# Will this change to a Trainium2 kernel pass its check?

The kernel runs 3 model parts in a row (dcn, ernie, nllbd) on the 8 cores of one Trainium2 chip. It is written with Tile and Bass and kept as a source tree under src/, which a build step joins into one file. The check builds it, runs it in the instruction-level simulator with the race detector on, and compares the outputs with a reference. The source before the change passes.

## The change

~~~diff
--- /dev/null
+++ b/src/common/warm.py
@@ -0,0 +1,6 @@
+from concourse import mybir
+def spin(k, bank, n):
+    ps = k.arena.bank(bank, (128, 256), mybir.dt.float32, name="spin")
+    for i in range(n):
+        k.nc.tensor.matmul(ps[:, :128], lhsT=k.ones[:], rhs=k.ident[:], start=True, stop=True)
+
--- a/src/schedule.py
+++ b/src/schedule.py
@@ -1,6 +1,6 @@
 from contextlib import ExitStack
 from concourse import mybir
-from src.common import consts, norms
+from src.common import consts, norms, warm
 from src.common.arena import Arena
 from src.common.exchange import Exchange
 from src.common.kernel import Kernel
@@ -66,6 +66,8 @@
         early, late = ernie_config.EARLY, ernie_config.LATE
         qkv.own(k)
         qkv.peer(k)
+        steps(k.memory)
+        k.stream.release("nllbd.memory")
         attention.values(k, 0)
         rest = other_work(k, late)
         fill = lambda gap: steps(rest, FILL.get(gap, 0))
@@ -74,22 +76,23 @@
         steps(rest)
         store(k, 1, k.done2, k.y1, slice(192, 768))
         k.exchange.finish()
-FILL = {"mo": 4, "x1": 2, "pp": 3, "over": 3}
-FILL |= {"norm a": 2, "m0": 2, "y0": 3, "norm c": 3, "softmax 1": 2, "m1": 4, "y1": 4, "norm m": 4, "hid": 6, "y2": 2}
+FILL = {"mo": 3, "x1": 2, "pp": 3, "over": 4, "norm a": 3, "softmax 0": 1, "m0": 3, "y0": 4}
+FILL |= {"norm c": 4, "softmax 1": 2, "m1": 5, "y1": 5, "norm m": 4, "y2": 2}
 def steps(work, n=None):
     for _ in work if n is None else range(n):
         if n is not None:
             next(work, None)
 def first_layer(k, me, other):
+    warm.spin(k, 7, 36)
     load.turn(k)
     ernie_tables.fetch(k, other, k.nc.scalar)
-    nllbd_tables.fetch(k, k.nc.scalar)
     k.tmp = k.new("dcn.tmp")
     k.dcn_vec.cast()
     k.dcn_vec.add("d3", "n", dcn_config.KT)
     cross.layer(k, 0, [0, 1])
     deep.first(k, 0, [2, 3])
     deep.first(k, 1, [4, 5])
+    nllbd_tables.fetch(k, k.nc.scalar)
     cross.layer(k, 1, [0, 1])
     ernie, nllbd = ernie_plan.loads(k.ins, me), nllbd_plan.loads(k.ins, me)
     memory.fetch(k, k.nc.sync)
@@ -102,8 +105,8 @@
     last.own()
     k.nllbd_vec.cast()
     nllbd_tables.mask(k)
-    steps(memory.run(k, [2, 3]))
-    k.stream.release("nllbd.memory")
+    k.memory = memory.run(k, [2, 3])
+    steps(k.memory, 8)
     ernie_tables.build(k, 6)
     norm.finish(k)
     last.peer()
~~~

## Review

The change adds a spin of matmuls on bank 7, moves nllbd_tables.fetch, and splits memory.run across two phases. Which order of steps does src/schedule.py set before the change?

~~~text
$ cat -n src/schedule.py | sed -n '1,80p'
1	from contextlib import ExitStack
2	from concourse import mybir
3	from src.common import consts, norms
4	from src.common.arena import Arena
5	from src.common.exchange import Exchange
6	from src.common.kernel import Kernel
7	from src.common.spmd import Core
8	from src.common.stream import CALM, SLOT, Stream
9	from src.dcn import config as dcn_config
10	from src.dcn import cross, deep, load, norm
11	from src.dcn import out as dcn_out
12	from src.dcn import plan as dcn_plan
13	from src.ernie import attention, mlp, oproj, qkv
14	from src.ernie import config as ernie_config
15	from src.ernie import out as ernie_out
16	from src.ernie import plan as ernie_plan
17	from src.ernie import tables as ernie_tables
18	from src.nllbd import config as nllbd_config
19	from src.nllbd import inputs, layer, memory
20	from src.nllbd import plan as nllbd_plan
21	from src.nllbd import tables as nllbd_tables
22	BF16 = mybir.dt.bfloat16
23	ET = mybir.EngineType
24	STAGES = [
25	    *("dcn.load", "dcn.c0", "dcn.d1", "dcn.c1", "dcn.d2", "dcn.d3", "ernie.qkv"),
26	    *("early.attn", "early.mlp", "nllbd.mem", "nllbd.run", "late.attn", "late.mlp"),
27	]
28	BESIDE = {
29	    "late.attn": {"early.attn", "early.mlp", "nllbd.mem", "nllbd.run"},
30	    "late.mlp": {"early.mlp", "nllbd.mem", "nllbd.run"},
31	}
32	RING = 27
33	def buffers():
34	    ring = [("ring", (128, RING * SLOT // 2), BF16, STAGES[0], STAGES[-1])]
35	    fixed = [(n, s, d, STAGES[0], STAGES[-1]) for n, s, d in consts.BUFFERS]
36	    return ring + fixed + dcn_plan.BUFFERS + ernie_plan.BUFFERS + nllbd_plan.BUFFERS
37	def shards():
38	    return dcn_config.shards() | ernie_config.shards() | nllbd_config.shards()
39	def run(tc, ins, outs):
40	    nc = tc.nc
41	    k = Kernel(tc, ins, outs)
42	    with ExitStack() as stack:
43	        k.arena = Arena(tc, STAGES, buffers(), BESIDE)
44	        k.arena.open(stack)
45	        k.y0 = nc.dram_tensor("y0_rank0", [1024, 1024], BF16)
46	        k.y1 = nc.dram_tensor("y1_rank0", [768, 1024], BF16)
47	        landing = dcn_plan.SHARED + ernie_plan.SHARED + nllbd_plan.SHARED
48	        for name in landing:
49	            k.new(name)
50	        shared = [k[n][:] for n in landing] + [k.y0[:, :], k.y1[:, :]]
51	        me, other = Core(nc.sync), Core(nc.scalar)
52	        load.vectors(k, nc.scalar)
53	        load.fetch(k, load.tiles(k), me, nc.sync)
54	        k.stream = Stream(tc, k.arena.sbuf_pool, k.arena.where["ring"], RING, nc.sync)
55	        dcn = dcn_plan.loads(ins, me)
56	        k.stream.follow(dcn[:6])
57	        k.stream.depth = CALM
58	        k.stream.follow(dcn[6:])
59	        consts.build(k)
60	        k.exchange = stack.enter_context(Exchange(tc, sems=48, shared=shared))
61	        norms.load_tables(k)
62	        stages(k, me, other)
63	def stages(k, me, other):
64	    with k.tc.manual_schedule(engines={ET.PE, ET.Activation, ET.DVE, ET.Pool, ET.SP}):
65	        first_layer(k, me, other)
66	        early, late = ernie_config.EARLY, ernie_config.LATE
67	        qkv.own(k)
68	        qkv.peer(k)
69	        attention.values(k, 0)
70	        rest = other_work(k, late)
71	        fill = lambda gap: steps(rest, FILL.get(gap, 0))
72	        front(k, early, fill)
73	        layer.run(k, [4, 5, 6, 7], fill, lambda: stored_early(k))
74	        steps(rest)
75	        store(k, 1, k.done2, k.y1, slice(192, 768))
76	        k.exchange.finish()
77	FILL = {"mo": 4, "x1": 2, "pp": 3, "over": 3}
78	FILL |= {"norm a": 2, "m0": 2, "y0": 3, "norm c": 3, "softmax 1": 2, "m1": 4, "y1": 4, "norm m": 4, "hid": 6, "y2": 2}
79	def steps(work, n=None):
80	    for _ in work if n is None else range(n):
~~~

The arena decides where bank 7 and the stage buffers lie. How does src/common/arena.py place buffers and hand out PSUM banks?

~~~text
$ cat -n src/common/arena.py | sed -n '1,80p'
1	from concourse import bass, mybir
2	LIMIT = 207 * 1024
3	BANKS = 8
4	BANK_BYTES = 2048
5	def _size(shape, dtype):
6	    n = mybir.dt.size(dtype)
7	    for d in shape[1:]:
8	        n *= d
9	    return -(-n // 64) * 64
10	class Arena:
11	    def __init__(self, tc, stages, buffers, beside):
12	        self.tc, self.where, self.specs, self.when = tc, {}, {}, {}
13	        place = {name: i for i, name in enumerate(stages)}
14	        for name, shape, dtype, first, last in buffers:
15	            assert name not in self.specs, name
16	            self.specs[name] = (shape, dtype)
17	            used = set(stages[place[first] : place[last] + 1])
18	            self.when[name] = used, used.union(*(beside.get(s, ()) for s in used))
19	        self._place()
20	    def _meet(self, a, b):
21	        (a, near_a), (b, near_b) = self.when[a], self.when[b]
22	        return bool(a & near_b or b & near_a)
23	    def _place(self):
24	        size = {n: _size(*spec) for n, spec in self.specs.items()}
25	        for name in sorted(size, key=lambda n: (-size[n], n)):
26	            at = 0
27	            for lo, hi in sorted((self.where[o], self.where[o] + size[o]) for o in self.where if self._meet(o, name)):
28	                if at + size[name] <= lo:
29	                    break
30	                at = max(at, hi)
31	            self.where[name] = at
32	        self.top = max(self.where[n] + size[n] for n in size)
33	        assert self.top <= LIMIT, f"SBUF plan needs {self.top} bytes per partition: {sorted((-s, n) for n, s in size.items())[:50]}"
34	    def open(self, stack):
35	        self.sbuf_pool = stack.enter_context(self.tc.tile_pool(name="arena", bufs=1))
36	        self.psum_pool = stack.enter_context(self.tc.tile_pool(name="banks", bufs=1, space=bass.MemoryType.PSUM))
37	    def sb(self, name):
38	        shape, dtype = self.specs[name]
39	        return self.sbuf_pool.tile(list(shape), dtype, name=name.replace(".", "_"), offset=self.where[name])
40	    def bank(self, index, shape, dtype=mybir.dt.float32, name="acc"):
41	        assert _size(shape, dtype) <= BANK_BYTES and index < BANKS, (index, shape)
42	        return self.psum_pool.tile(list(shape), dtype, name=name, offset=index * BANK_BYTES)
~~~

The split of memory.run depends on where the generator yields. What does src/nllbd/memory.py allocate and read, and in which order?

~~~text
$ cat -n src/nllbd/memory.py | sed -n '1,80p'
1	from concourse import mybir
2	from src.common import stream
3	from src.nllbd import config as c
4	from src.nllbd import proj
5	BF16 = mybir.dt.bfloat16
6	def fetch(k, engine):
7	    n = k.new("nllbd.mem.n")
8	    move = n[:], k.ins["nllbd_mem"].rearrange("(t p) f -> p t f", p=128)
9	    stream.fetch(k.tc, engine, k.tc.alloc_semaphore("nllbd_mem"), [move], [n])
10	def run(k, banks):
11	    nc, n, t = k.nc, k["nllbd.mem.n"], k.new("nllbd.mem.t")
12	    for i in range(c.KT):
13	        pt = k.arena.bank(banks[i % 2], (128, c.MEM_TILES, 128), BF16, name="turn")
14	        for j in range(c.MEM_TILES):
15	            nc.tensor.transpose(pt[:, j, :], n[:, j, i :: c.KT], k.ident[:])
16	        (nc.scalar.copy if i % 2 else nc.vector.tensor_copy)(t[:, i, :], pt[:].rearrange("p t n -> p (t n)"))
17	        yield
18	    proj.heads(k, proj.small(k, "ck"), t, "b_ck", k.new("nllbd.ck")[:], banks[0])
19	    yield
20	    proj.rows(k, proj.small(k, "cv"), t, c.MEM_TILES, "b_cv", k.new("nllbd.cv")[:], banks[1])
21	    yield
~~~

The lines show memory.run yielding after each of c.KT rounds of transposes, then after ck and after cv. Which stages does src/nllbd/plan.py give the memory tiles?

~~~text
$ cat -n src/nllbd/plan.py | sed -n '1,80p'
1	from concourse import mybir
2	from src.common.stream import Load, packed
3	from src.nllbd import config as c
4	F32, BF16 = mybir.dt.float32, mybir.dt.bfloat16
5	ALL = (128, c.KT, c.POS)
6	WIDE = (c.POS, 1024)
7	NORMS = ("g_a", "b_a", "g_c", "b_c", "g_m", "b_m")
8	OWN = ("b_q", "b_k", "b_cq", "b_ck", "b_up")
9	BIAS_ROWS = ("b_v", "b_cv", "b_o", "b_co", "b_down")
10	ROWS = 8 * len(NORMS) + 4 + 4
11	SMALL = {"memory": ("ck", "cv"), "small": ("q", "k", "v", "o", "cq", "co")}
12	MEM, RUN = "dcn.d3", "nllbd.run"
13	BUFFERS = [
14	    ("nllbd.vec.raw", (128, ROWS), BF16, "dcn.load", MEM),
15	    ("nllbd.vec.cols", (128, ROWS), F32, "dcn.load", RUN),
16	    ("nllbd.rows", (1, len(BIAS_ROWS), 128), BF16, "dcn.load", RUN),
17	    ("nllbd.tq", (c.POS, 1), F32, "dcn.load", MEM),
18	    ("nllbd.tk", (c.POS, c.POS), F32, "dcn.load", MEM),
19	    ("nllbd.mask", (c.POS, c.POS), BF16, "dcn.load", RUN),
20	    ("nllbd.mem.n", (128, c.MEM_TILES, 1024), BF16, "dcn.c1", MEM),
21	    ("nllbd.mem.t", (128, c.KT, c.MEM), BF16, MEM, MEM),
22	    ("nllbd.ck", (128, c.MEM), BF16, MEM, RUN),
23	    ("nllbd.cv", (128, c.MEM_TILES, c.OWN), BF16, MEM, RUN),
24	    ("nllbd.take", WIDE, BF16, "dcn.load", RUN),
25	    ("nllbd.x1", WIDE, F32, RUN, RUN),
26	    ("nllbd.x2", WIDE, F32, RUN, RUN),
27	    ("nllbd.xn", WIDE, BF16, RUN, RUN),
28	    ("nllbd.bn", (c.POS, 2, 6), F32, RUN, RUN),
29	    ("nllbd.mv", (c.POS, 4), F32, RUN, RUN),
30	    ("nllbd.h", ALL, BF16, RUN, RUN),
31	    ("nllbd.qk", (128, 2, c.POS), BF16, RUN, RUN),
32	    ("nllbd.v", (c.POS, 1, c.OWN), BF16, RUN, RUN),
33	    ("nllbd.p", (c.POS, 2, c.MEM), BF16, RUN, RUN),
34	    ("nllbd.pt", (128, 2, c.MEM_TILES, c.POS), BF16, RUN, RUN),
35	    ("nllbd.st", (c.POS, 4, 2), F32, RUN, RUN),
36	    ("nllbd.tops", (c.POS, 4, 2, 2), F32, RUN, RUN),
37	    ("nllbd.mix", (128, 2, c.POS), BF16, RUN, RUN),
38	    ("nllbd.y", (c.POS, 3, c.OWN), BF16, RUN, RUN),
39	    ("nllbd.hid", (128, 4 * c.POS), BF16, RUN, RUN),
40	    ("nllbd.out", WIDE, BF16, RUN, RUN),
41	]
42	LANDING = [
43	    *((f"nllbd.m{i}", ALL, BF16, "dcn.load", RUN) for i in range(2)),
44	    *((f"nllbd.y{i}", (c.POS, 8, c.OWN), BF16, "dcn.load", RUN) for i in range(3)),
45	    ("nllbd.hall", (128, 8, 4 * c.POS), BF16, "dcn.load", RUN),
46	]
47	BUFFERS += LANDING
48	SHARED = ["nllbd.take", *(name for name, *_ in LANDING)]
49	def loads(ins, core):
50	    w = {n: ins["nllbd_w_" + n] for names in (*SMALL.values(), ("up", "down")) for n in names}
51	    rows = {n: packed(a, c.KT) for n, a in w.items()}
52	    for n in ("o", "co"):
53	        rows[n] = w[n].rearrange("(k p) n -> p k n", p=128)
54	    rows["down"] = w["down"].rearrange("(r p b) n -> p r b n", r=8, b=4)
55	    def several(load):
56	        parts = [(lambda t, i=i: t[:, i], rows[n]) for i, n in enumerate(SMALL[load])]
57	        return Load("nllbd." + load, (len(parts), 8, 128), parts)
58	    up = Load("nllbd.up", (8, c.HIDDEN), [(lambda t: t[:], rows["up"])])
59	    down = Load("nllbd.down", (8, 4, 128), [(lambda t, r=r: t[:, r], rows["down"][:, r]) for r in range(8)])
60	    return [several("memory"), several("small"), up, down]
~~~

Which buffers and stages does src/ernie/plan.py set?

~~~text
$ cat -n src/ernie/plan.py | sed -n '1,80p'
1	from concourse import mybir
2	from src.common.stream import Load, halves, packed
3	from src.common.spmd import span
4	from src.ernie import config as c
5	F32, BF16 = mybir.dt.float32, mybir.dt.bfloat16
6	BOTH = (128, 2 * c.KT, c.TOK)
7	QKV, ATTN = "ernie.qkv", "late.attn"
8	BUFFERS = [
9	    ("ernie.vec.raw", (128, 16), BF16, "dcn.load", "dcn.d3"),
10	    ("ernie.vec.cols", (128, 16), F32, "dcn.load", "late.mlp"),
11	    ("ernie.tab.n", (c.TILE, 4, c.DIM // 2), BF16, "dcn.load", "dcn.d3"),
12	    ("ernie.tab.d", (c.TILE, 4, c.DIM), BF16, "dcn.load", "dcn.d3"),
13	    ("ernie.tab", (128, 2, c.TOK), BF16, "dcn.load", QKV),
14	    ("ernie.tabr", (128, 2, c.TOK), F32, QKV, QKV),
15	    ("ernie.turn", (128, 128), BF16, "dcn.load", QKV),
16	    ("ernie.tq", (128, 2), F32, "dcn.load", "dcn.d3"),
17	    ("ernie.tk", (128, 4, c.KEYS), F32, "dcn.load", "dcn.d3"),
18	    ("ernie.mask", (128, 2, 4, c.KEYS), BF16, "dcn.load", ATTN),
19	    ("ernie.sq", BOTH, BF16, QKV, QKV),
20	    ("ernie.r", (128, c.TOK), F32, QKV, QKV),
21	    ("ernie.gx", BOTH, BF16, QKV, QKV),
22	    ("ernie.kv", (128, 2, c.TOK), BF16, QKV, "late.mlp"),
23	    ("ernie.qs", (128, 2, 2, c.TOK), BF16, QKV, QKV),
24	    ("ernie.rope", (128, 2, 2, 2, c.TOK), BF16, QKV, QKV),
25	    ("ernie.kvall", (128, 4, 2, c.TOK), BF16, "dcn.load", ATTN),
26	    ("ernie.vt", (128, c.KEY_TILES, 4, c.KEYS), BF16, QKV, QKV),
27	    ("ernie.v", (128, c.KEY_TILES, c.DIM), BF16, QKV, ATTN),
28	    ("ernie.q", (128, c.UNITS, c.HEADS, c.ROWS), BF16, QKV, ATTN),
29	    ("ernie.st", (128, c.UNITS, 2), F32, QKV, ATTN),
30	    ("ernie.tops", (128, c.UNITS, 2, 2), F32, QKV, ATTN),
31	]
32	SHARED = ["ernie.kvall"]
33	def part_buffers(part):
34	    n, tiles, name = part.n, part.units[0] // 2 + 1, part.name
35	    block = (128, c.KT, n)
36	    attn, rest = name + ".attn", name + ".mlp"
37	    own = [
38	        ("p", (128, 3, tiles, 128), BF16, attn, attn),
39	        ("pt", (128, 2, tiles, 128), BF16, attn, attn),
40	        ("mo", (128, c.HEADS, n), BF16, attn, rest),
41	        ("x1", block, F32, rest, rest),
42	        ("x1o", block, BF16, rest, rest),
43	        ("gx", (128, 2 * c.KT, 2, n), BF16, rest, rest),
44	        ("sq", (128, 2 * c.KT, 2, n), BF16, rest, rest),
45	        ("r", (128, 2 * n), F32, rest, rest),
46	        ("act", (128, 2, 3, part.group, 2 * n), BF16, rest, rest),
47	        ("hid", (128, c.MT, 2 * n), BF16, rest, rest),
48	        ("part", (128, 2, 2, c.KT, n), BF16, rest, rest),
49	        ("yo", block, BF16, rest, rest),
50	        *((f"out{i}", (rows, c.HALF), BF16, rest, rest) for i, rows in enumerate(part.tiles)),
51	    ]
52	    landing = [("mp", (128, c.HEADS, n), BF16), ("x1p", (128, 3, c.KT, n), BF16), ("pp", (128, 4, c.KT, n), BF16)]
53	    own += [(s, shape, d, "dcn.load", rest) for s, shape, d in landing]
54	    return [(f"{name}.{s}", *spec) for s, *spec in own]
55	BUFFERS += part_buffers(c.EARLY) + part_buffers(c.LATE)
56	SHARED += [f"{p.name}.{s}" for p in (c.EARLY, c.LATE) for s in ("mp", "x1p", "pp")]
57	def loads(ins, core):
58	    w = {n: ins[f"ernie_w_{n}"] for n in ("q", "k", "v", "o", "gate", "up", "down")}
59	    own_first = list(enumerate(core.halves(c.HALF)))
60	    def rows(n, start):
61	        return packed(w[n][span(start, c.HALF), :], c.KT)
62	    kv = [(lambda t, h=h, i=i: t[:, h, i], rows(n, start)) for h, start in own_first for i, n in enumerate(("k", "v"))]
63	    out = [Load("ernie.kv", (2, 2, c.KT, c.DIM), kv), *halves("ernie.q", core, w["q"], c.HALF)]
64	    heads = [
65	        (lambda t, h=h: t[:, h * c.HEADS : (h + 1) * c.HEADS], w["o"][span(start, 1024), :].rearrange("(k p) n -> p k n", p=128))
66	        for h, start in enumerate(core.halves(1024))
67	    ]
68	    out.append(Load("ernie.o", (2 * c.HEADS, c.HALF), heads))
69	    for n in ("gate", "up"):
70	        parts = [(lambda t, h=h: t[:, h * c.KT : (h + 1) * c.KT], rows(n, start)) for h, start in own_first]
71	        out.append(Load("ernie." + n, (2 * c.KT, c.HIDDEN), parts))
72	    return out + [Load("ernie.down", (c.MT, 1024), [(lambda t: t[:], packed(w["down"], c.MT))])]
~~~

The ordering of k.memory with qkv depends on what the qkv functions take. Which banks, tiles and weights do qkv.own and qkv.peer use and release?

~~~text
$ cat -n src/ernie/qkv.py | sed -n '1,80p'
1	from concourse import mybir
2	from src.common import norms
3	from src.common.matmul import Accumulators, blocked, project
4	from src.ernie import config as c
5	F32 = mybir.dt.float32
6	ALU = mybir.AluOpType
7	KV, STAT, Q, ROT = 4, 5, (6, 7, 0, 1), (2, 3)
8	def own(k):
9	    k.new("ernie.gx"), k.new("ernie.sq")
10	    _scaled(k, 0, k["dcn.yo"][:, :, 64:])
11	    k.kv_acc = Accumulators(k, [KV], c.TOK, 2)
12	    k.q_acc = [Accumulators(k, [b], c.TOK, 2) for b in Q]
13	    _project(k, 0)
14	def _scaled(k, half, x):
15	    gx, sq = (k[n][:, half * c.KT : (half + 1) * c.KT, :] for n in ("ernie.gx", "ernie.sq"))
16	    norms.gain_and_square(k, x, gx, sq, lambda i: k.ernie_vec.col("g_a", half * c.KT + i))
17	def _project(k, half, kv=True, q=range(4)):
18	    first = half * c.KT
19	    how = dict(first=half == 0, last=half == 1)
20	    gx = k["ernie.gx"][:, first : first + c.KT]
21	    if kv:
22	        w = k.stream.get("ernie.kv")[:, half].rearrange("p m k c -> p k m c")
23	        project(k, k.kv_acc, range(2), [(w, 0, gx, c.KT)], **how)
24	    for g in q:
25	        w = blocked(k.stream.get(f"ernie.q.{half}")[:])
26	        project(k, k.q_acc[g], range(2), [(w, 0, gx, c.KT)], column=2 * g, **how)
27	def peer(k):
28	    nc = k.nc
29	    _scaled(k, 1, k["dcn.yp"][:])
30	    _project(k, 1, q=())
31	    r, tab = k.new("ernie.r"), k.new("ernie.tabr")
32	    ps = norms.column_sums(k, STAT, [k["ernie.sq"][:]], c.TOK)
33	    norms.rstd(k, r[:], ps[:], c.EPS, scale=1.0 / (2 * c.HALF))
34	    nc.vector.tensor_tensor(tab[:], k["ernie.tab"][:], norms.over(r[:], 2), op=ALU.mult)
35	    kv, copies, tmp = k.new("ernie.kv"), k.new("ernie.qs"), k.new("ernie.rope")
36	    nc.vector.tensor_tensor(kv[:, 1, :], k.kv_acc(1), r[:], op=ALU.mult)
37	    rope(k, kv[:, 0:1, :], k.kv_acc.tiles[0][:, 0:1, :], copies[:, 1, 0:1], tmp[:, 1, :, 0:1], ROT[1])
38	    k.stream.release("ernie.kv")
39	    kvall = k["ernie.kvall"]
40	    k.exchange.gather_half(lambda pair: kvall[:, pair], kv[:])
41	    q = k.new("ernie.q")
42	    for g in range(4):
43	        _project(k, 1, kv=False, q=(g,))
44	        out = q[:, :, 2 * g : 2 * g + 2, :].rearrange("p s h n -> p h s n")
45	        rope(k, out, k.q_acc[g].tiles[0][:], copies[:, g % 2], tmp[:, g % 2], ROT[g % 2])
46	    k.stream.release("ernie.q.0", "ernie.q.1")
47	def rope(k, out, raw, copy, tmp, bank):
48	    nc, tab, n = k.nc, k["ernie.tabr"], raw.shape[1]
49	    cos, sin = (norms.over(tab[:, i, :], n) for i in range(2))
50	    nc.scalar.copy(copy, raw)
51	    rot = k.arena.bank(bank, (128, n, c.TOK), F32, name="rot")
52	    for i in range(n):
53	        nc.tensor.matmul(rot[:, i, :], lhsT=k["ernie.turn"][:], rhs=copy[:, i, :], start=i == 0, stop=i == n - 1)
54	    a, b = tmp[:, 0], tmp[:, 1]
55	    nc.vector.tensor_tensor(a, raw, cos, op=ALU.mult)
56	    nc.vector.tensor_tensor(b, rot[:], sin, op=ALU.mult)
57	    if len(out.shape) == 4:
58	        a, b = (x.rearrange("p h (s n) -> p h s n", n=c.ROWS) for x in (a, b))
59	    nc.vector.tensor_tensor(out, a, b, op=ALU.add)
~~~

mem.t ends at dcn.d3 and ernie.gx, sq and others begin at ernie.qkv, so the two late projections may read an overwritten or blocked slot. What sizes does src/ernie/config.py give?

~~~text
$ cat -n src/ernie/config.py | sed -n '1,70p'
1	from dataclasses import dataclass
2	STRIDE = 4
3	TOK = 192
4	TILE = 96
5	HALF = 512
6	KT = HALF // 128
7	HEADS = 8
8	DIM = 128
9	ROWS = 16
10	UNITS = TOK // ROWS
11	KEYS = 32
12	KEY_TILES = TOK // KEYS
13	HIDDEN = 768
14	MT = HIDDEN // 128
15	SCALE = 0.088388348
16	EPS = 1e-6
17	NEG = -(2.0**30)
18	@dataclass(frozen=True)
19	class Part:
20	    name: str
21	    first: int
22	    n: int
23	    group: int
24	    tiles: tuple
25	    @property
26	    def span(self):
27	        return slice(self.first, self.first + self.n)
28	    @property
29	    def units(self):
30	        return list(reversed(range(self.first // ROWS, (self.first + self.n) // ROWS)))
31	EARLY = Part("early", 0, 48, 3, (48,))
32	LATE = Part("late", 48, 144, 1, (72, 72))
33	def shards():
34	    die = ("core_b", "hbm")
35	    out = {f"ernie_w_{n}": (None, "hbm") for n in ("q", "k", "v", "o")}
36	    out |= {f"ernie_w_{n}": (None, die) for n in ("gate", "up")}
37	    return out | {"ernie_w_down": (die, None)}
38	def rows_of(view, first, n, at):
39	    return view.rearrange("(n s) f -> n s f", s=STRIDE)[first : first + n, at, :].rearrange("n o f -> n (o f)")
~~~

The offset of nllbd.mem.t needs the sizes in the plan. What values do c.KT, MEM, MEM_TILES, POS, OWN and HIDDEN have in src/nllbd/config.py?

~~~text
$ cat -n src/nllbd/config.py | sed -n '1,50p'
1	POS = 96
2	PART = POS // 2
3	KT = 8
4	DIM = 64
5	HEADS = 2
6	OWN = HEADS * DIM
7	MEM = 384
8	MEM_TILES = MEM // 128
9	HIDDEN = 512
10	SCALE = 0.125
11	EPS = 1e-5
12	NEG = -(2.0**30)
13	ALL = ("core_a", "core_b", "hbm")
14	def shards():
15	    cols = (None, ALL)
16	    out = {f"nllbd_w_{n}": cols for n in ("q", "k", "v", "o", "cq", "ck", "cv", "co", "up", "down")}
17	    out |= {f"nllbd_b_{n}": (ALL,) for n in ("q", "k", "v", "o", "cq", "ck", "cv", "co", "up", "down")}
18	    return out
~~~

The late projections are calls of proj.small, heads and rows. Which tiles and banks does src/nllbd/proj.py read for them?

~~~text
$ cat -n src/nllbd/proj.py | sed -n '1,60p'
1	from concourse import mybir
2	from src.common.matmul import Accumulators, blocked, project
3	from src.nllbd import config as c
4	from src.nllbd import plan
5	F32 = mybir.dt.float32
6	ACT = mybir.ActivationFunctionType
7	ALU = mybir.AluOpType
8	def small(k, name):
9	    load = next(load for load, names in plan.SMALL.items() if name in names)
10	    return k.stream.get("nllbd." + load)[:, plan.SMALL[load].index(name)]
11	def heads(k, w, x, bias, out, bank):
12	    acc = Accumulators(k, [bank], x.shape[2], 1)
13	    project(k, acc, [0], [(blocked(w), 0, x, c.KT)])
14	    k.nc.scalar.activation(out, acc(0), ACT.Identity, bias=k.nllbd_vec.col(bias))
15	def rows(k, w, x, tiles, bias, out, bank):
16	    nc, blocks = k.nc, x.shape[1]
17	    n = x.shape[2] // tiles
18	    ps = k.arena.bank(bank, (n, tiles, c.OWN), F32, name="rows")
19	    row = k["nllbd.rows"][:, plan.BIAS_ROWS.index(bias), :]
20	    for t in range(tiles):
21	        nc.tensor.matmul(ps[:, t, :], lhsT=k.ones[0:1, :n], rhs=row, start=t == 0, stop=False)
22	        for i in range(blocks):
23	            stop = t == tiles - 1 and i == blocks - 1
24	            nc.tensor.matmul(ps[:, t, :], lhsT=x[:, i, t * n : (t + 1) * n], rhs=w[:, i, :], start=False, stop=stop)
25	    nc.scalar.copy(out, ps[:])
26	def output(k, step, w, x, bias, old, new, bank, fill):
27	    y, landed = k["nllbd.y"][:, step, :], k[f"nllbd.y{step}"]
28	    rows(k, w, x, 1, bias, y.rearrange("p (t n) -> p t n", t=1), bank)
29	    k.exchange.gather_all(landed[:], y)
30	    fill(f"y{step}")
31	    landed = landed[:].rearrange("p r n -> p (r n)")
32	    for cols in (slice(0, 512), slice(512, 1024)):
33	        k.nc.vector.tensor_tensor(new[:, cols], old[:, cols], landed[:, cols], op=ALU.add)
~~~

A tile at an overlapping offset may wait for the older tile or invalidate it. The rule for slots shared by explicit offset should stand in the pages on Tile. Which lines of docs speak of overlap, release or deadlock?

~~~text
$ grep -rnE 'overlap|deadlock|release|offset=' docs
(library or docs, not printed)
~~~

Config gives c.KT 8, so eight steps cover the transposes; the grep pointed to docs/trainium-docs/programming-models/02-tile.md lines 29 to 54. What does Tile do when an overlapping older tile is read after a newer one is written?

~~~text
$ cat -n docs/trainium-docs/programming-models/02-tile.md | sed -n '28,75p'
(library or docs, not printed)
~~~

02-tile.md says that the first write of an offset tile waits for the last use of earlier tiles on its bytes; the two late projections are such uses of nllbd.mem.t. Which engines write ernie.sq in gain_and_square and read it in column_sums?

~~~text
$ cat -n src/common/norms.py | sed -n '1,50p'
1	from concourse import mybir
2	ALU = mybir.AluOpType
3	ACT = mybir.ActivationFunctionType
4	TABLES = "natural_log_exp_and_others"
5	def load_tables(k):
6	    k.nc.scalar.preload_act_table_set(TABLES)
7	def rstd(k, out, var, eps, scale=1.0):
8	    k.nc.scalar.activation(out, var, ACT.Ln, bias=k.eps[eps][: out.shape[0], :], scale=scale)
9	    k.nc.scalar.activation(out, out, ACT.Exp, scale=-0.5)
10	def column_sums(k, bank, parts, width):
11	    ps = k.arena.bank(bank, (128, width), name="stat")
12	    blocks = [p[:, i, :] for p in parts for i in range(p.shape[1])]
13	    for i, x in enumerate(blocks):
14	        k.nc.tensor.matmul(ps[:], lhsT=k.ones[:], rhs=x, start=i == 0, stop=i == len(blocks) - 1)
15	    return ps
16	def gain_and_square(k, x, gx, sq, cols):
17	    for i in range(x.shape[1]):
18	        k.nc.vector.tensor_scalar(gx[:, i, :], x[:, i, :], cols(i), None, op0=ALU.mult)
19	    k.nc.vector.tensor_tensor(sq, x, x, op=ALU.mult)
20	def over(ap, n):
21	    return ap.rearrange("p (o w) -> p o w", o=1).broadcast_to([ap.shape[0], n, ap.shape[1]])
~~~

Line 64 of src/schedule.py puts five engines in a manual schedule. Which lines of docs say what order manual_schedule keeps?

~~~text
$ grep -rnE manual_schedule docs/trainium-docs/programming-models/02-tile.md
(library or docs, not printed)
~~~

DVE writes ernie.sq (norms.py line 19) and PE reads it (line 14), and listed engines keep the written order. The offsets follow from arena.py, the plans and the stages and buffers of src/schedule.py. Does the check stop on the wait cycle through nllbd.mem.t?

## Verdict

1. The change runs eight memory steps (c.KT = 8, the transposes) in first_layer and leaves the ck and cv projections until after qkv.peer. Before, they ended before qkv.own.
2. nllbd.mem.t is planned for dcn.d3 alone. Sorted by size: ring 0-110592, nllbd.hall to 116736, nllbd.mem.n to 122880, nllbd.mem.t 122880-129024.
3. Stage ernie.qkv: ernie.gx 116736-119808, ernie.q 125952-129024, ernie.rope 119808-122880, ernie.sq 122880-125952. So ernie.sq and ernie.q share bytes with nllbd.mem.t.
4. DVE writes ernie.sq in qkv.own (norms.py line 19). Tile holds that write until the last use of nllbd.mem.t, now the PE matmuls of proj.heads and proj.rows. On PE, column_sums of qkv.peer (line 14) stands ahead of them and reads ernie.sq. manual_schedule keeps that order: a cycle, which the build should refuse.
5. ernie.gx lies on nllbd.mem.n, whose readers, the transposes, still come first: closed.

Forecast: deadlock.

## The check

~~~text
tile_stack_dcn_ernie_nllbd.py: 38 modules, 1416 lines
E   concourse.bass_interp.DeadlockException: Deadlock detected!
E   Tile ernie_sq_2093 (needed by I-2098, InstTensorTensor from src/common/norms.py:19) is waiting for a slot of tag 'offset=122880 bytes=3072 bufs=1 align_bytes=32' of pool 'arena' (bufs=1); live tiles on the bytes of that tag's free slots: nllbd_mem_t_1830.
E   If tiles on the same bytes must be live at the same time, give one of them other bytes, for example with offset= or a larger ring window.
Core 0 deadlocked waiting for tile slot ernie_sq_2093 (space=SB, bytes=393216, tag=Some("offset=122880 bytes=3072 bufs=1 align_bytes=32_arena_95")) in I-2098
(cores stuck: [0]; every core's waits and its program are in check.log)
1 failed
~~~

## Finding the cause

The message names ernie_sq and nllbd_mem_t at offset 122880, as forecast. A longer stage for nllbd.mem.t looks like the cure, yet the fills change too. Which gap names does src use with fill?

~~~text
$ grep -rnE 'fill|yield|dcn\.out|stored\(' src
src/ernie/tables.py:43:    for at, fill, base in ((0, -1.0, -1), (1, 1.0, 0)):
src/ernie/tables.py:45:            out=view[:, :, at], in_=view[:, :, at], pattern=[[-2, 64]], compare_op=ALU.not_equal, fill=fill, base=base, channel_multiplier=1
src/ernie/mlp.py:15:            yield
src/ernie/mlp.py:18:        yield
src/ernie/mlp.py:33:            yield
src/ernie/mlp.py:40:    yield
src/ernie/attention.py:29:            yield
src/ernie/attention.py:31:        yield
src/ernie/oproj.py:14:                yield
src/ernie/oproj.py:23:    yield
src/nllbd/proj.py:26:def output(k, step, w, x, bias, old, new, bank, fill):
src/nllbd/proj.py:30:    fill(f"y{step}")
src/nllbd/layer.py:3:def run(k, banks, fill, halfway):
src/nllbd/layer.py:6:    fill("over")
src/nllbd/layer.py:7:    inputs.norm(k, x0, "a", banks[2:4], fill)
src/nllbd/layer.py:8:    attention.own(k, banks, fill)
src/nllbd/layer.py:9:    fill("m0")
src/nllbd/layer.py:10:    proj.output(k, 0, proj.small(k, "o"), k["nllbd.m0"], "b_o", x0, x1, banks[0], fill)
src/nllbd/layer.py:11:    inputs.norm(k, x1, "c", banks[2:4], fill)
src/nllbd/layer.py:12:    attention.cross(k, banks, fill)
src/nllbd/layer.py:13:    fill("m1")
src/nllbd/layer.py:15:    proj.output(k, 1, proj.small(k, "co"), k["nllbd.m1"], "b_co", x1, x2, banks[0], fill)
src/nllbd/layer.py:17:    inputs.norm(k, x2, "m", banks[2:4], fill)
src/nllbd/layer.py:19:    fill("hid")
src/nllbd/layer.py:20:    proj.output(k, 2, k.stream.get("nllbd.down")[:].rearrange("p r b n -> p (r b) n"), hidden, "b_down", x2, out, banks[1], fill)
src/nllbd/inputs.py:16:def norm(k, x, which, banks, fill):
src/nllbd/inputs.py:28:    fill("norm " + which)
src/nllbd/memory.py:17:        yield
src/nllbd/memory.py:19:    yield
src/nllbd/memory.py:21:    yield
src/nllbd/attention.py:6:def attend(k, q, keys, v, mask, step, banks, fill):
src/nllbd/attention.py:19:    fill(f"softmax {step}")
src/nllbd/attention.py:40:def own(k, banks, fill):
src/nllbd/attention.py:46:    attend(k, qk[:, 0, :], qk[:, 1, :], part, k["nllbd.mask"][:], 0, banks, fill)
src/nllbd/attention.py:47:def cross(k, banks, fill):
src/nllbd/attention.py:51:    attend(k, qk[:, 0, :], k["nllbd.ck"][:], part, None, 1, banks, fill)
src/schedule.py:73:        fill = lambda gap: steps(rest, FILL.get(gap, 0))
src/schedule.py:74:        front(k, early, fill)
src/schedule.py:75:        layer.run(k, [4, 5, 6, 7], fill, lambda: stored_early(k))
src/schedule.py:115:    yield from attention.Attention(k, part, [0, 1], [2], [3]).steps()
(59 lines in all)
~~~

The late steps come from other_work and run inside the fills, beside nllbd.run, which gets banks 4 to 7; BESIDE keeps the late.attn buffers off its bytes. What does src/ernie/attention.py yield, and which tiles does it open?

~~~text
$ cat -n src/ernie/attention.py | sed -n '1,75p'
1	from concourse import mybir
2	from src.common import softmax
3	from src.ernie import config as c
4	F32, BF16 = mybir.dt.float32, mybir.dt.bfloat16
5	def values(k, bank):
6	    pt = k.arena.bank(bank, (128, c.KEY_TILES, c.DIM), BF16, name="turn")
7	    vt = k.new("ernie.vt")
8	    k.nc.scalar.copy(vt[:], k["ernie.kvall"][:, :, 1, :].rearrange("p j (t n) -> p t j n", n=c.KEYS))
9	    for t in range(c.KEY_TILES):
10	        k.nc.tensor.transpose(pt[:, t, :], vt[:, t].rearrange("p j n -> p (j n)"), k.ident[:])
11	    k.nc.vector.tensor_copy(k.new("ernie.v")[:], pt[:])
12	    k.new("ernie.st"), k.new("ernie.tops")
13	class Attention:
14	    def __init__(self, k, part, scores, turned, mixed):
15	        self.k, self.part = k, part
16	        self.banks = scores, turned, mixed
17	        self.p, self.pt, self.mo = (k.new(f"{part.name}.{n}") for n in ("p", "pt", "mo"))
18	    def steps(self):
19	        units = list(enumerate(self.part.units))
20	        flight = []
21	        for unit in units + [None, None]:
22	            flight.append((*unit, self.exponents(*unit, self.scores(*unit))) if unit else None)
23	            oldest, middle, _ = ([None, None] + flight)[-3:]
24	            out = self.product(*oldest[:2]) if oldest else None
25	            if middle:
26	                self.flip(*middle)
27	            if oldest:
28	                self.keep(oldest[1], out)
29	            yield
30	        self.k.exchange.swap([(self.k[f"{self.part.name}.mp"][:], self.mo[:])])
31	        yield
32	    def scores(self, turn, s):
33	        k, nc, tiles = self.k, self.k.nc, s // 2 + 1
34	        keys = k["ernie.kvall"][:, :, 0, :].rearrange("p j (t n) -> p t j n", n=c.KEYS)
35	        rows = k["ernie.q"][:, s].rearrange("p h n -> p (h n)")
36	        banks, out = self.banks[0], []
37	        for first in range(0, tiles, 4):
38	            n = min(4, tiles - first)
39	            at = banks[(first // 4 if tiles > 4 else turn) % len(banks)]
40	            ps = k.arena.bank(at, (128, 4, 4, c.KEYS), F32, name="score")
41	            last = first + n == tiles
42	            nc.tensor.matmul(ps[:, :n], lhsT=rows, rhs=keys[:, first : first + n], start=True, stop=not last)
43	            if last:
44	                nc.tensor.matmul(ps[:, n - 1], lhsT=k.ident[:], rhs=k["ernie.mask"][:, s % 2], start=False, stop=True)
45	            out.append(ps[:, :n].rearrange("p t j n -> p (t j n)"))
46	        return out
47	    def exponents(self, turn, s, ps):
48	        p = self.p[:, turn % 3]
49	        out = [p[:, 4 * i : 4 * i + x.shape[1] // 128].rearrange("p t n -> p (t n)") for i, x in enumerate(ps)]
50	        softmax.exponents(self.k, ps, out, self.k["ernie.st"][:, s], self.k["ernie.tops"][:, s], c.SCALE)
51	        return out
52	    def flip(self, turn, s, p):
53	        k, turned, tiles = self.k, self.banks[1], s // 2 + 1
54	        softmax.normalize(k, p, k["ernie.st"][:, s], k["ernie.tops"][:, s])
55	        pt = k.arena.bank(turned[turn % len(turned)], (128, c.KEY_TILES, 128), BF16, name="turn")
56	        for t in range(tiles):
57	            k.nc.tensor.transpose(pt[:, t, :], self.p[:, turn % 3, t, :], k.ident[:])
58	        k.nc.scalar.copy(self.pt[:, turn % 2, :tiles], pt[:, :tiles])
59	    def product(self, turn, s):
60	        k, mixed, tiles = self.k, self.banks[2], s // 2 + 1
61	        out = k.arena.bank(mixed[turn % len(mixed)], (128, 128), F32, name="mix")
62	        for t in range(tiles):
63	            w = self.pt[:, turn % 2, t, :]
64	            k.nc.tensor.matmul(out[:], lhsT=k["ernie.v"][:, t, :], rhs=w, start=t == 0, stop=t == tiles - 1)
65	        return out
66	    def keep(self, s, out):
67	        at = s * c.ROWS - self.part.first
68	        mo = self.mo[:, :, at : at + c.ROWS]
69	        self.k.nc.vector.tensor_copy(mo, out[:].rearrange("p (h n) -> p h n", n=c.ROWS))
~~~

FILL's keys other than mo, x1 and pp match gap names printed in src/nllbd, and attention.py yields per unit with late banks 0 to 3. Does the kernel pass once the plan keeps nllbd.mem.t through ernie.qkv?

The build stops at ernie_sq_2093, whose first write (src/common/norms.py line 19, DVE) waits for nllbd_mem_t_1830 at offset 122880. The change leaves proj.heads and proj.rows of memory.run, which read nllbd.mem.t, until after qkv.peer, with steps(k.memory, 8) in first_layer and steps(k.memory) in stages. src/nllbd/plan.py still ends nllbd.mem.t at dcn.d3, so Arena._place gives the first half of its bytes, 122880-125952, to ernie.sq. On PE the late projections stand behind the column_sums matmuls that read ernie.sq, and manual_schedule keeps that order, so the write waits for readers that wait for it. The plan can keep nllbd.mem.t apart through ernie.qkv; the late projections can then stay where the change put them.

~~~diff
--- a/src/nllbd/plan.py
+++ b/src/nllbd/plan.py
@@ -18,7 +18,7 @@
     ("nllbd.tk", (c.POS, c.POS), F32, "dcn.load", MEM),
     ("nllbd.mask", (c.POS, c.POS), BF16, "dcn.load", RUN),
     ("nllbd.mem.n", (128, c.MEM_TILES, 1024), BF16, "dcn.c1", MEM),
-    ("nllbd.mem.t", (128, c.KT, c.MEM), BF16, MEM, MEM),
+    ("nllbd.mem.t", (128, c.KT, c.MEM), BF16, MEM, "ernie.qkv"),
     ("nllbd.ck", (128, c.MEM), BF16, MEM, RUN),
     ("nllbd.cv", (128, c.MEM_TILES, c.OWN), BF16, MEM, RUN),
     ("nllbd.take", WIDE, BF16, "dcn.load", RUN),
~~~

The cycle should go: ernie.sq moves to offset 133632 and ernie.q to 159872, and the plan likely stays under the 211968 bytes of LIMIT. The check likely passes; the new FILL counts and the table queue are the parts least examined.

~~~text
tile_stack_dcn_ernie_nllbd.py: 38 modules, 1416 lines
Relative error of output 0 in the simulator: 4.282e-03
Relative error of output 1 in the simulator: 5.282e-03
Relative error of output 2 in the simulator: 6.229e-03
1 passed
~~~

## Why

In src/schedule.py the change leaves the ck and cv projections of memory.run, which read nllbd.mem.t, until after qkv.peer, while src/nllbd/plan.py still ends that tile at dcn.d3. The arena therefore still lays ernie.sq on its bytes, at offset 122880. The build stopped with ernie_sq_2093, needed at src/common/norms.py line 19, waiting for a slot while nllbd_mem_t_1830 was live there. On PE, the column_sums matmuls of qkv.peer, which read ernie.sq, were written ahead of the late projections, which closed a cycle. Extending nllbd.mem.t to ernie.qkv in the plan, with nothing else altered, made the check pass. In these runs, the build failed where nllbd.mem.t had readers after its planned last stage and ernie.sq shared its bytes, and the versions whose planned stages covered those readers passed.

Read before the verdict: src/schedule.py:1-80, src/common/arena.py:1-80, src/nllbd/memory.py:1-80, src/nllbd/plan.py:1-80, src/ernie/plan.py:1-80, src/ernie/qkv.py:1-80, src/ernie/config.py:1-70, src/nllbd/config.py:1-50, src/nllbd/proj.py:1-60, docs/trainium-docs/programming-models/02-tile.md:28-75, src/common/norms.py:1-50.
